# Will this change to a Trainium2 kernel pass its check?

The kernel runs 3 model parts in a row (tinystar, lstm, stablelm) on the 8 cores of one Trainium2 chip. It is written with Tile and Bass and kept as a source tree under src/, which a build step joins into one file. The check builds it, runs it in the instruction-level simulator with the race detector on, and compares the outputs with a reference. The source before the change passes.

## The change

~~~diff
--- a/src/common/consts.py
+++ b/src/common/consts.py
@@ -6,7 +6,7 @@
         nc = lanes.nc
         region = arena.region("const")
         self.ident = region.take("ident", [P, P], BF16)
-        self.ones = region.take("ones", [1, 2 * P], BF16)
+        self.ones = region.take("ones", [P, 2 * P], BF16)
         self.core = region.take("core_col", [P, 1], F32)
         self.minus_half = region.take("minus_half", [P, 1], F32)
         ident32 = self.ident32 = region.take("ident32", [P, P], F32)
--- a/src/duet.py
+++ b/src/duet.py
@@ -53,8 +53,8 @@
     def pieces(self):
         every = range(4)
         return (
-            (self.second_drive, self.pump(4), self.drive(1, every), self.turn(4)),
-            (self.drive(2, every), self.own_inputs, self.columns, self.turn(2)),
+            (self.second_drive, self.pump(3), self.drive(1, every), self.turn(4)),
+            (self.drive(2, every), self.own_inputs, self.columns, self.pump(2), self.turn(2)),
             (self.product(0), self.first_rows, self.turned_rows(0), self.turn(2), self.warm(7)),
             (self.statistics, self.drive(3, every)),
             (self.own_columns, self.pump(2), self.qkv(0), self.qkv(1), self.rotate),
--- a/src/lstm/load.py
+++ b/src/lstm/load.py
@@ -9,7 +9,7 @@
     return view[:, bass.ds(pid, 1)]
 def loads(ins, c, p):
     bias = ins["lstm_b_in"].rearrange("(o g c u) -> o g c u", o=1, g=4, c=8)
-    b_in = Load(p.b_in, *((p.b_in[:, q * P:(q + 1) * P], bias[:, q, bass.ds(c.pid, 1), :].rearrange("o c u -> o (c u)")) for q in range(4)))
+    b_in = Load(p.b_in, *((p.b_in[0:1, q * P:(q + 1) * P], bias[:, q, bass.ds(c.pid, 1), :].rearrange("o c u -> o (c u)")) for q in range(4)))
     c0 = own(c.pid, ins["lstm_c0"].rearrange("b (c u) -> b c u", c=8)).rearrange("b c u -> b (c u)")
     b_row = own(c.pid, ins["lstm_b_o"].rearrange("(o c n) -> o c n", o=1, c=8)).rearrange("o c n -> o (c n)")
     w_own = own(c.pid, ins["lstm_w_o"].rearrange("(k p) (c u) -> p c k u", p=P, c=8)).rearrange("p c k u -> p (c k) u")
--- a/src/lstm/plan.py
+++ b/src/lstm/plan.py
@@ -23,12 +23,13 @@
         self.y0 = arena.region("act", skip=46080).take("y0", [P, FT * P], BF16)
         const = arena.region("const", skip=11 * 1024)
         self.w_own = const.take("ls_w_own", [P, KT, P], BF16)
-        self.b_in = const.take("ls_b_in", [1, 4 * P], BF16)
+        self.b_in = const.take("ls_b_in", [P, 4 * P], BF16)
         self.b_own = const.take("ls_b_own", [P, 1], F32)
         raw = arena.region("raw")
         self.w_in = raw.take("ls_w_in", [P, KT, 4 * P], BF16)
         self.w_back = raw.take("ls_w_back", [P, KT, 4 * P], BF16)
-        self.h0 = [arena.region("ring", skip=(8 + 9 * i) * 1024).take(f"ls_h0{i}", [SEQS, HID // 2], BF16) for i in range(2)]
+        keys = arena.region("keys", skip=60 * 1024 + P)
+        self.h0 = [keys.take(f"ls_h0{i}", [SEQS, HID // 2], BF16) for i in range(2)]
         late = arena.region("ring", skip=62 * 1024)
         self.c0 = late.take("ls_c0", [SEQS, P], BF16)
         self.b_row = late.take("ls_b_row", [1, P], BF16)
--- a/src/schedule.py
+++ b/src/schedule.py
@@ -28,13 +28,12 @@
     for i, slot in ((0, 5), (2, 2), (4, 3), (6, 4)):
         for load in values[i:i + 2]:
             load.over(slots[slot])
-    w_back, w_in, h0a, h0b, c0, *rest = lstm_load.loads(ins, c, ls)
-    for slot, loads in ((0, (h0a, *w_q)), (1, (h0b, *w_k)), (6, (c0, *w_v))):
+    w_back, w_in, h0a, h0b, c0, b_row, b_in, w_own = lstm_load.loads(ins, c, ls)
+    for slot, loads in ((0, w_q), (1, w_k), (6, (c0, *w_v))):
         for load in loads:
             load.over(slots[slot])
-    (w_up, *rest_1), early = second[3:], second[:3]
-    return [*first, *early, *keys[:2], w_up, *keys[2:10], *rest_1, *values[:2], w_back, w_in, *keys[10:], *w_v, c0, *rest, *w_q, h0a, *w_k, h0b,
-            *values[2:12], *w_o, *values[12:]]
+    return [*first, *second[:3], w_back, w_in, h0a, h0b, b_in, w_own, *keys[:2], second[3], *keys[2:4], *second[4:], *keys[4:7], c0, b_row,
+            *keys[7:15], *values[:2], *w_v, *w_q, *w_k, *values[2:4], keys[15], *values[4:12], *w_o, *values[12:]]
 def run(tc, ins, outs):
     nc = tc.nc
     arena, lanes = Arena(nc), Lanes(tc, DMAS)
@@ -49,6 +48,6 @@
     buffers = [*(t[:] for t in (*ts.kvall, *ts.htx, ts.partx, *ls.xt, *ls.state, sl.x, *sl.mixall, *sl.y2all)), *outputs.buffers()]
     with Exchange(tc, SENDS, buffers) as exchange:
         hand_over = lambda s, ready: lstm_start.turned(s, arena, c, ls, ready)
-        tinystar.run(lanes, arena, c, ts, stream, exchange, ins, vectors, ls.y0, hand_over, keys)
+        tinystar.run(lanes, arena, c, ts, stream, exchange, ins, vectors, (ls.b_in, sl.bias), ls.y0, hand_over, keys)
         Duet(lanes, arena, c, ls, sl, keys, stream, exchange, ins, vectors).run(outputs)
 
--- a/src/stablelm/load.py
+++ b/src/stablelm/load.py
@@ -7,7 +7,7 @@
     for n, name in enumerate(("stablelm_g_a", "stablelm_b_a")):
         s.load(lane, p.rows[n * KT:(n + 1) * KT, :], ins[name].rearrange("(r p) -> r p", p=P), engine=act)
     for n, name in enumerate(("stablelm_b_q", "stablelm_b_k", "stablelm_b_v")):
-        s.load(lane, p.bias[:, n * OWN:(n + 1) * OWN], ins[name].rearrange("(o n) -> o n", o=1), engine=act)
+        s.load(lane, p.bias[0:1, n * OWN:(n + 1) * OWN], ins[name].rearrange("(o n) -> o n", o=1), engine=act)
     for n, name in enumerate(("stablelm_cos", "stablelm_cos", "stablelm_sin", "stablelm_sin")):
         s.load(lane, p.cs16[:, n, :], ins[name][0:1, :].partition_broadcast(P).rearrange("p o n -> p (o n)"), engine=act)
     s.done(lane, p.rows, p.bias, p.cs16)
--- a/src/stablelm/plan.py
+++ b/src/stablelm/plan.py
@@ -7,7 +7,7 @@
         const = arena.region("const", skip=14 * KB + 512)
         self.rows = const.take("sl_rows", [2 * KT, P], BF16)
         self.vec = const.take("sl_vec", [P, 2 * KT], F32)
-        self.bias = const.take("sl_bias", [1, 3 * OWN], BF16)
+        self.bias = const.take("sl_bias", [P, 3 * OWN], BF16)
         self.cs16 = const.take("sl_cs16", [P, 4, ROT], BF16)
         self.cs = const.take("sl_cs", [P, 4, ROT], F32)
         self.stack = const.take("sl_stack", [P, OWN // HEADS], BF16)
--- a/src/tinystar/layers.py
+++ b/src/tinystar/layers.py
@@ -1,18 +1,18 @@
 from src.tinystar import attend, ffn, project, start
 from src.tinystar.config import E, LAYERS
-def run(lanes, arena, c, p, stream, exchange, ins, vectors, y, tail, keys):
-    gap = start.run(lanes, arena, c, p, stream, ins, vectors)
+def run(lanes, arena, c, p, stream, exchange, ins, vectors, rows, y, tail, keys):
+    gap = start.run(lanes, arena, c, p, stream, ins, vectors, (*p.rows, *rows))
     for l in range(LAYERS):
         project.run(lanes, arena, c, p, l, stream, 0, keys if l else None)
         exchange.gather(p.kvall[l][:], p.kv[:])
         if l == 0:
-            start.later(lanes, arena, c, p, stream, 7, ins, gap, vectors)
-        attend.run(lanes, arena, c, p, l, stream, (3, 14)[l])
+            start.later(lanes, arena, c, p, stream, 14, ins, gap, vectors)
+        attend.run(lanes, arena, c, p, l, stream, (2, 14)[l])
         if l == 0:
             start.second_vectors(lanes, arena, c, p)
             lanes.nc.gpsimd.memset(p.qt[E:E + 1, :, :], 0.0)
         if l == 0:
-            ffn.run(lanes, arena, c, p, l, stream, exchange, (9, 2, 3))
+            ffn.run(lanes, arena, c, p, l, stream, exchange, (3, 2, 4))
         else:
-            ffn.run(lanes, arena, c, p, l, stream, exchange, (3, 5, 0), y, tail, lambda s: keys.turn(s, 14))
+            ffn.run(lanes, arena, c, p, l, stream, exchange, (2, 4, 0), y, tail, lambda s: keys.turn(s, 14))
 
--- a/src/tinystar/plan.py
+++ b/src/tinystar/plan.py
@@ -37,7 +37,7 @@
         late = arena.region("act", skip=43904)
         assert act.at <= late.at
         self.maskt = late.take("ts_maskt", [P, 2, P], BF16)
-        self.rows = [const.take(f"ts_rows{l}", [1, 2 * D], BF16) for l in range(LAYERS)]
+        self.rows = [const.take(f"ts_rows{l}", [P, 2 * D], BF16) for l in range(LAYERS)]
         self.vrows = [const.take(f"ts_vrows{l}", [VECTORS - B_Q, P], BF16) for l in range(LAYERS)]
         self.vec16 = [const.take(f"ts_vec16{l}", [P, G_M], BF16) for l in range(LAYERS)]
         self.other16 = [const.take(f"ts_other16{l}", [P, B_Q - G_M], BF16) for l in range(LAYERS)]
--- a/src/tinystar/start.py
+++ b/src/tinystar/start.py
@@ -26,10 +26,12 @@
     s.done(s.dve, gap, p.mask, c.core)
     s.done(s.act, p.maskt, arena.pairs[3])
     s.done(s.pe, arena.pairs[3])
-def run(lanes, arena, c, p, stream, ins, vectors):
+def run(lanes, arena, c, p, stream, ins, vectors, rows):
     nc = lanes.nc
     gap = arena.region("act", skip=36 * 1024).take("gap", [P, 2 * P], F32)
     gaps(nc, gap)
+    for t in rows:
+        nc.gpsimd.memset(t[:], 0.0)
     with Section(lanes, "start") as s:
         load.first_vectors(s, ins, p, 0, vectors, nc.scalar)
         stream.pump(s, 2)
~~~

## Review

The diff moves the two ls_h0 tiles from region ring to region keys at skip 60 * 1024 + P and widens ls_b_in from one partition to P. This look, taken from the hunk in src/lstm/plan.py, asks which tiles and regions that plan places and in which order.

~~~text
$ cat -n src/lstm/plan.py | sed -n '1,60p'
1	from src.common.types import BF16, F32, P
2	from src.lstm.config import AHEAD, FT, HID, KT, PER, SEQS, STEPS
3	class Plan:
4	    def inputs(self, n, k):
5	        src = self.xt[0] if n == 0 else self.xt[1]
6	        return src[:].rearrange("p r (n f b) -> p n f r b", f=FT, b=PER)[:, max(n - 1, 0), k]
7	    def __init__(self, arena):
8	        early = arena.region("act", skip=3072)
9	        self.xt = [early.take(f"ls_xt{i}", [P, 8, n * FT * PER], BF16) for i, n in enumerate(AHEAD)]
10	        act = arena.region("act", skip=12 * 1024)
11	        self.state = [act.take(f"ls_state{i}", [P, 2, KT, SEQS], BF16) for i in range(4)]
12	        h0t = act.at
13	        self.h0t = act.take("ls_h0t", [P, KT, SEQS], BF16)
14	        self.xown = arena.place("ls_xown", [P, STEPS, SEQS], BF16, h0t)
15	        act = arena.region("act", skip=36 * 1024)
16	        self.send = [act.take(f"ls_send{i}", [P, SEQS], BF16) for i in range(2)]
17	        self.cell = [act.take(f"ls_cell{i}", [P, SEQS], F32) for i in range(2)]
18	        self.gate = act.take("ls_gate", [P, 4, SEQS], F32)
19	        self.prod = act.take("ls_prod", [P, 2, SEQS], F32)
20	        self.xsend = act.take("ls_xsend", [P, STEPS, FT, PER], BF16)
21	        self.yt = act.take("ls_yt", [P, 2, SEQS], BF16)
22	        self.y1 = [act.take(f"ls_y1{i}", [SEQS, 2, P], BF16) for i in range(4)]
23	        self.y0 = arena.region("act", skip=46080).take("y0", [P, FT * P], BF16)
24	        const = arena.region("const", skip=11 * 1024)
25	        self.w_own = const.take("ls_w_own", [P, KT, P], BF16)
26	        self.b_in = const.take("ls_b_in", [1, 4 * P], BF16)
27	        self.b_own = const.take("ls_b_own", [P, 1], F32)
28	        raw = arena.region("raw")
29	        self.w_in = raw.take("ls_w_in", [P, KT, 4 * P], BF16)
30	        self.w_back = raw.take("ls_w_back", [P, KT, 4 * P], BF16)
31	        self.h0 = [arena.region("ring", skip=(8 + 9 * i) * 1024).take(f"ls_h0{i}", [SEQS, HID // 2], BF16) for i in range(2)]
32	        late = arena.region("ring", skip=62 * 1024)
33	        self.c0 = late.take("ls_c0", [SEQS, P], BF16)
34	        self.b_row = late.take("ls_b_row", [1, P], BF16)
35	        self.first = late.take("ls_first", [P, P], BF16)
~~~

The plan places ls_b_in at const after ls_w_own from skip 11 * 1024, the old ls_h0 tiles in ring, and ls_w_in and ls_w_back at raw. The names arena.region and take in these lines lead to the arena. This look asks what size each region has, how take advances per partition, and whether a limit is asserted.

~~~text
$ cat -n src/common/arena.py | sed -n '1,60p'
1	from src.common.types import BF16, F32, P, U8
2	KB = 1024
3	SIZES = {F32: 4, BF16: 2, U8: 1}
4	REGIONS = {
5	    "const": (0, 17 * KB),
6	    "act": (17 * KB, 47616),
7	    "ring": (17 * KB + 47616, 63 * KB),
8	    "raw": (80 * KB + 47616, 16 * KB),
9	    "keys": (96 * KB + 47616, 64 * KB + 128),
10	}
11	END = 160 * KB + 47616 + 128
12	class Region:
13	    def __init__(self, arena, name, start, size):
14	        self.arena, self.name, self.at, self.end = arena, name, start, start + size
15	    def take(self, name, shape, dtype):
16	        size = SIZES[dtype]
17	        for n in shape[1:]:
18	            size *= n
19	        at = self.at
20	        self.at += -(-size // 32) * 32
21	        assert self.at <= self.end, f"{name} ends {self.at - self.end} bytes behind region {self.name}"
22	        return self.arena.place(name, shape, dtype, at)
23	class Arena:
24	    def __init__(self, nc):
25	        self.nc = nc
26	        self.base = -(-nc.sbuf_base // 32) * 32
27	        self.slab = nc.alloc_sbuf_tensor("arena", [P, END + 32], U8)
28	        self.pairs = [nc.alloc_psum_tensor(f"banks{2 * i}{2 * i + 1}", [P, 1024], F32) for i in range(4)]
29	    def place(self, name, shape, dtype, at):
30	        return self.nc.alloc_sbuf_tensor_at(name, list(shape), dtype, offset=self.base + at)
31	    def region(self, name, skip=0):
32	        start, size = REGIONS[name]
33	        return Region(self, name, start + skip, size - skip)
34	    def bank(self, i, n=1):
35	        first = i % 2 * 512
36	        return self.pairs[i // 2][:, first:first + 512 * n]
37	    def bank16(self, i, n=1):
38	        return self.bank(i, n).bitcast(BF16)
~~~

The arena lines give keys 64 * KB + 128 bytes, counted per partition, so skip 60 * 1024 + P leaves exactly 4 KB for the two ls_h0 tiles, and a one-row shape takes the same bytes as a P-row one. The schedule hunk reorders the loads and drops the over on h0a. This look asks how slots, keys and loads are assembled there.

~~~text
$ cat -n src/schedule.py | sed -n '1,56p'
1	from src.common.arena import Arena
2	from src.common.consts import Consts
3	from src.common.exchange import Exchange
4	from src.common.order import Lanes
5	from src.common.stream import RING, Stream
6	from src.duet import Duet
7	from src.outputs import Outputs
8	from src.lstm import load as lstm_load
9	from src.lstm import start as lstm_start
10	from src.lstm.config import STEPS
11	from src.lstm.plan import Plan as LstmPlan
12	from src.stablelm import load as stablelm_load
13	from src.stablelm.keys import Keys
14	from src.stablelm.plan import Plan as StablelmPlan
15	from src.tinystar import layers as tinystar
16	from src.tinystar import load as tinystar_load
17	from src.tinystar.plan import Plan as TinystarPlan
18	SENDS = 2 + 2 * 2 + 2 + STEPS + 1 + 1 + STEPS // 2 + 2 + 2
19	DMAS = RING + 4
20	def all_loads(ins, c, ts, ls, sl):
21	    first, second = tinystar_load.loads(ins, ts, 0), tinystar_load.loads(ins, ts, 1)
22	    keys = stablelm_load.cache(sl.raw, ins["stablelm_k_past"])
23	    values = stablelm_load.cache(sl.values, ins["stablelm_v_past"])
24	    w_q, w_k, w_v, w_o = stablelm_load.weights(ins, sl)
25	    slots = ts.slots.tensors
26	    for i, load in enumerate(values[12:]):
27	        load.over(sl.keys[i])
28	    for i, slot in ((0, 5), (2, 2), (4, 3), (6, 4)):
29	        for load in values[i:i + 2]:
30	            load.over(slots[slot])
31	    w_back, w_in, h0a, h0b, c0, *rest = lstm_load.loads(ins, c, ls)
32	    for slot, loads in ((0, (h0a, *w_q)), (1, (h0b, *w_k)), (6, (c0, *w_v))):
33	        for load in loads:
34	            load.over(slots[slot])
35	    (w_up, *rest_1), early = second[3:], second[:3]
36	    return [*first, *early, *keys[:2], w_up, *keys[2:10], *rest_1, *values[:2], w_back, w_in, *keys[10:], *w_v, c0, *rest, *w_q, h0a, *w_k, h0b,
37	            *values[2:12], *w_o, *values[12:]]
38	def run(tc, ins, outs):
39	    nc = tc.nc
40	    arena, lanes = Arena(nc), Lanes(tc, DMAS)
41	    ts, ls, sl = TinystarPlan(arena), LstmPlan(arena), StablelmPlan(arena)
42	    stream = Stream(lanes)
43	    def first(s, c):
44	        tinystar_load.first(s, ins, c, ts, lanes.dma())
45	    c = Consts(lanes, arena, first)
46	    outputs = Outputs(nc, outs, c.pid)
47	    stream.add(all_loads(ins, c, ts, ls, sl))
48	    keys, vectors = Keys(sl), lanes.dma()
49	    buffers = [*(t[:] for t in (*ts.kvall, *ts.htx, ts.partx, *ls.xt, *ls.state, sl.x, *sl.mixall, *sl.y2all)), *outputs.buffers()]
50	    with Exchange(tc, SENDS, buffers) as exchange:
51	        hand_over = lambda s, ready: lstm_start.turned(s, arena, c, ls, ready)
52	        tinystar.run(lanes, arena, c, ts, stream, exchange, ins, vectors, ls.y0, hand_over, keys)
53	        Duet(lanes, arena, c, ls, sl, keys, stream, exchange, ins, vectors).run(outputs)
~~~

The schedule lines show sl.keys as the tiles that values[12:] load over, and sl.raw as the destination of the sixteen key loads. The names sl.keys, sl.raw and sl.bias lead to src/stablelm/plan.py, which the diff also edits. This look asks who else lies in keys past 60 KB + 128 bytes and in const from 14 KB + 512.

~~~text
$ cat -n src/stablelm/plan.py | sed -n '1,60p'
1	from src.common.types import BF16, F32, P
2	from src.stablelm.config import BATCH, CHUNK, GROUPS, HALF, HEADS, KT, OWN, PER, ROT, RUN
3	KB = 1024
4	VALUES = (("ring", 45 * KB), ("ring", 18 * KB), ("ring", 27 * KB), ("ring", 36 * KB), ("raw", 0), ("ring", 0), ("keys", 0), ("keys", 8 * KB))
5	class Plan:
6	    def __init__(self, arena):
7	        const = arena.region("const", skip=14 * KB + 512)
8	        self.rows = const.take("sl_rows", [2 * KT, P], BF16)
9	        self.vec = const.take("sl_vec", [P, 2 * KT], F32)
10	        self.bias = const.take("sl_bias", [1, 3 * OWN], BF16)
11	        self.cs16 = const.take("sl_cs16", [P, 4, ROT], BF16)
12	        self.cs = const.take("sl_cs", [P, 4, ROT], F32)
13	        self.stack = const.take("sl_stack", [P, OWN // HEADS], BF16)
14	        self.place = const.take("sl_place", [P, PER], F32)
15	        self.quarter = const.take("sl_quarter", [P, GROUPS], F32)
16	        self.w = [arena.region("ring", skip=skip * KB).take(f"sl_w{n}", [P, KT, OWN], BF16) for n, skip in (("q", 0), ("k", 9), ("v", 54))]
17	        self.w_o = arena.region("ring", skip=9 * KB).take("sl_w_o", [P, KT, OWN], BF16)
18	        keys = arena.region("keys")
19	        self.keys = [keys.take(f"sl_k{i}", [P, CHUNK, P, 2], BF16) for i in range(BATCH // CHUNK)]
20	        keys = arena.region("keys", skip=P)
21	        self.raw = [keys.take(f"sl_raw{i}", [P, CHUNK, RUN], BF16) for i in range(BATCH // CHUNK)]
22	        places = [(name, skip + at) for name, skip in VALUES for at in (0, 4 * KB)]
23	        self.values = [arena.region(name, skip=skip).take(f"sl_v{i}", [P, CHUNK, RUN], BF16) for i, (name, skip) in enumerate(places)]
24	        early = arena.region("act")
25	        self.x = early.take("sl_x", [P, 8, P], BF16)
26	        self.xown = early.take("sl_xown", [P, OWN], BF16)
27	        self.st = early.take("sl_st", [P, 2, 6], F32)
28	        self.mv = early.take("sl_mv", [P, 2], F32)
29	        self.rstd = early.take("sl_rstd", [P, 1], F32)
30	        self.stat = early.take("sl_stat", [P, 8, GROUPS], F32)
31	        self.ht = arena.region("act", skip=26112).take("sl_ht", [P, KT, P], BF16)
32	        early = arena.region("act", skip=26112 + 4 * KB)
33	        self.qkv = early.take("sl_qkv", [P, 3 * OWN], F32)
34	        self.rot = early.take("sl_rot", [P, 2, 8 * 2 * ROT], F32)
35	        self.qd = early.take("sl_qd", [P, OWN], BF16)
36	        self.qx = early.take("sl_qx", [P, 2, HEADS, BATCH], BF16)
37	        assert early.at <= arena.region("act", skip=36 * KB).at
38	        late = arena.region("act", skip=8 * KB)
39	        self.y2all = [late.take(f"sl_y2all{i}", [P, 8, OWN], BF16) for i in range(2)]
40	        self.xn = arena.region("act", skip=43904).take("sl_xn", [P, HALF], BF16)
41	        dead = arena.region("const", skip=2 * KB)
42	        self.scores = dead.take("sl_scores", [P, GROUPS, P], F32)
43	        self.back = dead.take("sl_back", [P, GROUPS, P], BF16)
44	        self.weights = dead.take("sl_weights", [P, GROUPS, P], BF16)
45	        self.px = [dead.take(f"sl_px{g}", [P, 2, 8, PER], BF16) for g in range(GROUPS)]
46	        self.conv = dead.take("sl_conv", [P, 2, P], F32)
47	        assert dead.at <= arena.region("const", skip=11 * KB).at
48	        late = arena.region("act", skip=16 * KB)
49	        self.m1 = late.take("sl_m1", [P, HEADS, P], BF16)
50	        self.mix32 = late.take("sl_mix32", [P, OWN], F32)
51	        self.mixb = late.take("sl_mixb", [P, OWN], BF16)
52	        self.mixt = [late.take(f"sl_mixt{i}", [P, 2, P // 2], BF16) for i in range(2)]
53	        self.y2 = [late.take(f"sl_y2{i}", [P, OWN], BF16) for i in range(2)]
54	        late = arena.region("act", skip=3 * KB)
55	        self.mixall = [late.take(f"sl_mixall{i}", [P, 8, 2, P // 2], BF16) for i in range(2)]
~~~

The plan answers that sl_raw15 starts at P + 15 * 4 KB, the first byte of the new ls_h00, and sl_k15 covers it too. Hazards: the keys[15] load over ls_h0 before its read, pump counts, the memset of row tiles against row loads, const size. This look, from Stream and over in the schedule, asks where over, pump and turn are called.

~~~text
$ grep -rnE 'def (over|pump|add|cache|loads|turn|turned|done|load|grow|use|wait|need|ready|section|put|get|__enter__|__exit__|__init__|claim|hold|after|take)\b|\.pump\(|\.over\(|\.turn\(|class |h0\[|\.h0\b' src
src/duet.py:7:class Duet:
src/duet.py:8:    def __init__(self, lanes, arena, c, ls, sl, keys, stream, exchange, ins, vectors):
src/duet.py:12:    def turn(self, n):
src/duet.py:13:        return lambda s: self.keys.turn(s, n)
src/duet.py:14:    def pump(self, n):
src/duet.py:15:        return lambda s: self.stream.pump(s, n)
src/duet.py:56:            (self.second_drive, self.pump(4), self.drive(1, every), self.turn(4)),
src/duet.py:57:            (self.drive(2, every), self.own_inputs, self.columns, self.turn(2)),
src/duet.py:58:            (self.product(0), self.first_rows, self.turned_rows(0), self.turn(2), self.warm(7)),
src/duet.py:60:            (self.own_columns, self.pump(2), self.qkv(0), self.qkv(1), self.rotate),
src/duet.py:61:            (self.product(1), self.queries, self.decode.prepare, self.pump(4), self.scores(0), self.turned_rows(1)),
src/duet.py:62:            (self.pump(4), self.scores(1), self.scores(2), self.rows(0, 1), self.weigh(0), self.weigh(1)),
src/duet.py:80:            self.keys.turn(s, 6)
src/outputs.py:4:class Outputs:
src/outputs.py:5:    def __init__(self, nc, outs, pid):
src/tinystar/layers.py:17:            ffn.run(lanes, arena, c, p, l, stream, exchange, (3, 5, 0), y, tail, lambda s: keys.turn(s, 14))
src/tinystar/start.py:24:    n = moves.turn(s, c, ps, [p.mask[:, j * P:(j + 1) * P] for j in range(2)])
src/tinystar/start.py:35:        stream.pump(s, 2)
src/tinystar/start.py:56:        stream.pump(s, loads)
src/tinystar/start.py:65:class Arrived:
src/tinystar/project.py:12:        n = norm.turn(s, c, 6 + h, ps, [p.xn[:, k::KT] for k in ks], ready)
src/tinystar/project.py:63:        stream.pump(s, loads)
src/tinystar/project.py:65:            keys.turn(s, 4)
src/tinystar/plan.py:4:class Plan:
src/tinystar/plan.py:5:    def __init__(self, arena):
src/tinystar/ffn.py:71:        stream.pump(s, loads[0])
src/tinystar/ffn.py:96:        stream.pump(s, loads[1])
src/tinystar/ffn.py:109:        stream.pump(s, loads[2])
src/tinystar/attend.py:9:class Attend:
src/tinystar/attend.py:10:    def __init__(self, s, arena, c, p, l):
src/tinystar/attend.py:16:    def claim(self, *banks):
src/tinystar/attend.py:31:        n = moves.turn(s, self.c, ps, [p.vrow[high, j, :] for j in range(JT)], high)
src/tinystar/attend.py:66:    def turn(self, g, unit):
src/tinystar/attend.py:134:        stream.pump(s, loads)
src/tinystar/attend.py:155:                a.turn(g, unit)
src/tinystar/load.py:53:def loads(ins, p, l):
src/schedule.py:27:        load.over(sl.keys[i])
src/schedule.py:30:            load.over(slots[slot])
src/schedule.py:34:            load.over(slots[slot])
src/common/norm.py:20:def turn(s, c, bank, ps, tiles, ready):
(105 lines in all)
~~~

That listing gave the pump and turn sites of duet.py, start.py, ffn.py, attend.py and project.py, but stopped at 40 of 105 lines before Stream. The schedule imports Stream from src/common/stream.py. This look asks what over does to a load, in which order pump issues loads, and which tile or semaphore each waits for.

~~~text
$ cat -n src/common/stream.py | sed -n '1,80p'
1	RING, RUN = 10, 512
2	def split(out, in_, n):
3	    return [(out[:, i:i + n], in_[:, i:i + n]) for i in range(0, out.shape[1], n)]
4	class Load:
5	    def __init__(self, tensor, *copies, run=None):
6	        self.tensor, self.copies, self.names, self.run = tensor, copies, [tensor.name], run
7	    def over(self, *tensors):
8	        self.names += [t.name for t in tensors]
9	        return self
10	class Slots:
11	    def __init__(self, tensors):
12	        self.tensors, self.put, self.got = tensors, 0, 0
13	    def free(self, s, *tensors):
14	        s.hand(s.pe, *tensors)
15	        for t in tensors:
16	            s.give(t.name, s.pe)
17	    def load(self, view):
18	        self.put += 1
19	        t = self.tensors[(self.put - 1) % len(self.tensors)]
20	        return Load(t, *split(t[:], view, 1), run=RUN)
21	    def halves(self, low, high):
22	        load = self.load(low)
23	        half = load.tensor.shape[0] // 2
24	        return Load(load.tensor, *split(load.tensor[0:half], low, 1), *split(load.tensor[half:], high, 1), run=RUN)
25	    def take(self):
26	        self.got += 1
27	        return self.tensors[(self.got - 1) % len(self.tensors)]
28	class Stream:
29	    def __init__(self, lanes):
30	        self.lanes = lanes
31	        self.rings = [lanes.dma() for i in range(RING)]
32	        self.loads, self.sent = [], 0
33	    def add(self, loads):
34	        self.loads += loads
35	    def pump(self, s, n=1):
36	        for load in self.loads[self.sent:self.sent + n]:
37	            lane = self.rings[self.sent % RING]
38	            s.sp.wait(lane, lane.n)
39	            s.claim(s.sp, *load.names)
40	            for out, in_ in load.copies:
41	                s.load(lane, out, in_, run=load.run)
42	            s.hand(lane, load.tensor)
43	            s.arrivals.setdefault(load.tensor.name, []).append((lane, lane.n))
44	            self.sent += 1
~~~

Stream answers that pump waits for the last count of its ring lane and claims only load.names, so the claim for the load of sl_raw15 names no ls_h0 tile unless cache adds it. The call lstm_start.turned in the schedule leads to src/lstm/start.py. This look asks where ls_h0 is read, by which engine, and what that hands on.

~~~text
$ cat -n src/lstm/start.py | sed -n '1,60p'
1	from src.common import moves
2	from src.common.types import P
3	from src.lstm import cell
4	from src.lstm.config import AHEAD, FIRST_I, KT, PER, SEQS
5	def turned(s, arena, c, p, ready):
6	    out = p.xsend[:].rearrange("p s f b -> p f s b")
7	    for h, (lane, first, n) in enumerate(((s.act, 0, 4), (s.dve, 4, 2))):
8	        s.pe.wait(s.dve, ready[h])
9	        ps = arena.bank16(6 + h)[:, 0:n * P]
10	        k = moves.turn(s, c, ps, [p.y0[:, f * P:(f + 1) * P] for f in range(first, first + n)])
11	        src = ps.rearrange("p (f i) -> p f i", i=P)[:, :, FIRST_I:].rearrange("p f (s b) -> p f s b", b=PER)
12	        moves.copy_after(s, lane, out[:, first:first + n], src, (s.pe, k))
13	        s.hand(lane, p.xsend)
14	        s.done(lane, arena.pairs[3])
15	    s.done(s.dve, p.y0)
16	    s.done(s.pe, p.y0, c.ident, arena.pairs[3])
17	def send_inputs(p, exchange):
18	    first = 0
19	    for xt, n in zip(p.xt, AHEAD):
20	        exchange.gather(xt[:], p.xsend[:, first:first + n].rearrange("p n f b -> p (n f b)"))
21	        first += n
22	def start_state(s, arena, c, p):
23	    nc = s.lanes.nc
24	    ps = arena.bank16(4)
25	    n = moves.turn(s, c, ps, [p.h0[k // 4][:, k % 4 * P:(k % 4 + 1) * P] for k in range(KT)], slice(0, SEQS))
26	    by_core = lambda t: t.rearrange("p k (r b) -> p k r b", r=8)
27	    natural = lambda t: t.rearrange("p (k b r) -> p k r b", r=8, b=PER)
28	    moves.copy_after(s, s.dve, by_core(p.h0t[:]), natural(ps[:, 0:KT * SEQS]), (s.pe, n))
29	    s.hand(s.dve, p.h0t)
30	    ps = arena.bank16(5)
31	    nc.tensor.transpose(ps[:, 0:SEQS], p.c0[:], c.ident[0:SEQS, 0:SEQS])
32	    n = s.pe.mark(nc.tensor.transpose(ps[:, SEQS:SEQS + 1], p.b_row[:], c.ident[0:1, 0:1]))
33	    moves.copy_after(s, s.act, by_core(p.cell[0][:].unsqueeze(1)), natural(ps[:, 0:SEQS]), (s.pe, n))
34	    moves.copy(s, s.act, p.b_own[:], ps[:, SEQS:SEQS + 1])
35	    cell.fold(s, p)
36	    s.done(s.pe, *p.h0, p.c0, p.b_row, c.ident, arena.pairs[2])
37	    s.done(s.dve, arena.pairs[2])
38	    s.done(s.act, p.cell[0], p.b_own, arena.pairs[2])
~~~

Line 25 of src/lstm/start.py has the tensor engine read both ls_h0 tiles in start_state, and line 36 marks them done only there. The duet hunk shows pieces with their pumps and turns. This look asks where in src/duet.py start_state stands relative to the pumps that may issue keys[15] and the turns that write sl_k15.

~~~text
$ cat -n src/duet.py | sed -n '1,80p'
1	from src.common import norm
2	from src.common.order import Section
3	from src.common.types import Act
4	from src.common.warm import warm
5	from src.lstm import cell, project, start, steps
6	from src.stablelm import attend, heads, load, output
7	class Duet:
8	    def __init__(self, lanes, arena, c, ls, sl, keys, stream, exchange, ins, vectors):
9	        self.lanes, self.arena, self.c, self.ls, self.sl, self.stream, self.exchange = lanes, arena, c, ls, sl, stream, exchange
10	        self.keys, self.decode = keys, attend.Decode(lanes.nc, arena, c, sl)
11	        self.own, self.vectors, self.ins = lanes.dma(), vectors, ins
12	    def turn(self, n):
13	        return lambda s: self.keys.turn(s, n)
14	    def pump(self, n):
15	        return lambda s: self.stream.pump(s, n)
16	    def drive(self, i, quarters, step=(0, 1)):
17	        return lambda s: cell.drive(s, self.arena, self.c, self.ls, i, quarters, step)
18	    def second_drive(self, s):
19	        self.drive(0, range(4), (1,))(s)
20	    def columns(self, s):
21	        load.columns(s, self.arena, self.c, self.sl, 4)
22	    def warm(self, n):
23	        def piece(s):
24	            warm(s, self.arena, 5, self.c.ident[:], self.ls.w_back[:, 0, :], n)
25	            s.done(s.pe, self.c.ident)
26	        return piece
27	    def own_inputs(self, s):
28	        project.own_columns(s, self.c, self.ls, s.dve)
29	    def product(self, i):
30	        return lambda s: project.product(s, self.arena, self.c, self.ls, i, 7)
31	    def turned_rows(self, i):
32	        return lambda s: project.turned(s, self.arena, self.c, self.ls, i, 7)
33	    def first_rows(self, s):
34	        project.first_rows(s, self.arena, self.c, self.ls, 6)
35	    def statistics(self, s):
36	        heads.statistics(s, self.sl)
37	    def own_columns(self, s):
38	        load.own_input(s, self.c, self.sl, self.own)
39	    def qkv(self, part):
40	        return lambda s: heads.project(s, self.arena, self.c, self.sl, part)
41	    def rotate(self, s):
42	        heads.rotate(s, self.sl)
43	    def queries(self, s):
44	        heads.spread(s, self.arena, self.c, self.sl, self.decode)
45	    def scores(self, g):
46	        return lambda s: self.decode.scores(s, g)
47	    def rows(self, *groups):
48	        return lambda s: self.decode.rows(s, *groups)
49	    def weigh(self, g):
50	        return lambda s: self.decode.weigh(s, g)
51	    def spread(self, g):
52	        return lambda s: self.decode.spread(s, g)
53	    def pieces(self):
54	        every = range(4)
55	        return (
56	            (self.second_drive, self.pump(4), self.drive(1, every), self.turn(4)),
57	            (self.drive(2, every), self.own_inputs, self.columns, self.turn(2)),
58	            (self.product(0), self.first_rows, self.turned_rows(0), self.turn(2), self.warm(7)),
59	            (self.statistics, self.drive(3, every)),
60	            (self.own_columns, self.pump(2), self.qkv(0), self.qkv(1), self.rotate),
61	            (self.product(1), self.queries, self.decode.prepare, self.pump(4), self.scores(0), self.turned_rows(1)),
62	            (self.pump(4), self.scores(1), self.scores(2), self.rows(0, 1), self.weigh(0), self.weigh(1)),
63	            (self.product(2), self.scores(3), self.turned_rows(2), self.rows(2, 3), self.weigh(2), self.weigh(3), self.spread(0),
64	             self.spread(1)),
65	        )
66	    def sends(self):
67	        ls, sl, gather = self.ls, self.sl, self.exchange.gather
68	        rows = lambda i: lambda: self.outputs.rows(self.exchange, ls, i)
69	        tokens, store = lambda: self.outputs.tokens(self.exchange, ls), self.outputs
70	        return ((), (tokens,), (lambda: gather(sl.x[:], ls.first[:]), store.store_tokens), (), (rows(0),), (),
71	                (rows(1), lambda: store.store_rows(0)), (rows(2),))
72	    def run(self, outputs):
73	        self.outputs = outputs
74	        lanes, arena, c, ls, sl = self.lanes, self.arena, self.c, self.ls, self.sl
75	        start.send_inputs(ls, self.exchange)
76	        with Section(lanes, "start_state") as s:
77	            start.start_state(s, arena, c, ls)
78	            c.table(s, Act.Exp)
79	            load.small(s, self.ins, sl, self.vectors)
80	            self.keys.turn(s, 6)
~~~

Line 77 of src/duet.py reads ls_h0 in section start_state, before the pieces that pump; the list has sixteen key loads whose last, keys[15], overwrites ls_h0. Whether sections order this depends on Section, imported from src/common/order.py. This look asks for the definition of Section.

~~~text
$ grep -rnE . src/common/order.py
1:class Lane:
2:    def __init__(self, engine, sem):
3:        self.engine, self.sem, self.n, self.seen = engine, sem, 0, {}
4:    def mark(self, inst, by=1):
5:        inst.then_inc(self.sem, by)
6:        self.n += by
7:        return self.n
8:    def wait(self, other, n):
9:        if n > self.seen.get(other, 0):
10:            self.engine.wait_ge(other.sem, n)
11:            self.seen[other] = n
12:    def wait_self(self):
13:        self.wait(self, self.n)
14:class Lanes:
15:    def __init__(self, tc, dmas):
16:        nc = tc.nc
17:        self.tc, self.nc = tc, nc
18:        self.spare = [tc.alloc_semaphore(f"dma{i}") for i in range(dmas)]
19:        self.pe = Lane(nc.tensor, tc.alloc_semaphore("lane_pe"))
20:        self.act = Lane(nc.scalar, tc.alloc_semaphore("lane_act"))
21:        self.dve = Lane(nc.vector, tc.alloc_semaphore("lane_dve"))
22:        self.pool = Lane(nc.gpsimd, tc.alloc_semaphore("lane_pool"))
23:        self.sp = Lane(nc.sync, None)
24:        self.dmas = []
25:    def dma(self):
26:        lane = Lane(None, self.spare.pop(0))
27:        self.dmas.append(lane)
28:        return lane
29:class Section:
30:    def __init__(self, lanes, name):
31:        self.lanes, self.name, self.keys, self.credits, self.arrivals = lanes, name, {}, {}, {}
32:        self.ends, self.hands, self.banks = {}, [], {}
33:        self.pe, self.act, self.dve, self.pool, self.sp = lanes.pe, lanes.act, lanes.dve, lanes.pool, lanes.sp
34:    def _all(self):
35:        return [self.pe, self.act, self.dve, self.pool, self.sp, *self.lanes.dmas]
36:    def __enter__(self):
37:        for lane in self._all():
38:            lane.n, lane.seen = 0, {}
39:        self.guard = self.lanes.tc.tile_critical(name=self.name, done=self.keys)
40:        self.guard.__enter__()
(76 lines in all)
~~~

Lines 29 to 40 show that a section resets all lane counts to zero and enters tc.tile_critical with a keys table; the definitions of claim, done and hand lie after line 40. This look asks whether leaving a section makes engines wait for each other, and whether claim orders a load against ls_h0.

~~~text
$ cat -n src/common/order.py | sed -n '40,76p'
40	        self.guard.__enter__()
41	        return self
42	    def done(self, lane, *tensors):
43	        self.banks.update({(lane, t.name): (lane.n, t) for t in tensors if t.name.startswith("banks")})
44	        self.ends.setdefault(lane, {}).update((t.name, t) for t in tensors if not t.name.startswith("banks"))
45	    def hand(self, lane, *tensors, skip=0):
46	        self.hands.append((lane, lane.n + skip, tensors))
47	    def alone(self, c, lane, *tensors):
48	        self.hand(lane, *tensors)
49	        lane.mark(lane.engine.copy(c.spark[:], c.minus_half[:]) if lane is self.act else lane.engine.engine_nop())
50	    def early(self, lane, *tensors):
51	        lane.engine.clobber_nop([lane.engine.lower_ap(t[:]) for t in tensors])
52	    def give(self, what, lane, n=None):
53	        self.credits.setdefault(what, []).append((lane, lane.n if n is None else n))
54	    def claim(self, lane, *what):
55	        for one in what:
56	            for other, n in self.credits.pop(one, ()):
57	                lane.wait(other, n)
58	    def arrived(self, lane, tensor):
59	        for dma, n in self.arrivals.get(tensor.name, ()):
60	            lane.wait(dma, n)
61	    def load(self, lane, out, in_, *tensors, engine=None, run=None):
62	        cap = {"max_dma_last_dim": run} if run else {}
63	        n = lane.mark((engine or self.lanes.nc.sync).dma_start(out=out, in_=in_, **cap), 16)
64	        if tensors:
65	            self.done(lane, *tensors)
66	        return n
67	    def __exit__(self, *args):
68	        if args[0] is None:
69	            for (lane, _), (n, bank) in self.banks.items():
70	                self.keys.setdefault((lane.sem, n), []).append(bank[:])
71	            for lane, n, tensors in self.hands:
72	                self.keys.setdefault((lane.sem, min(n, lane.n)), []).extend(t[:] for t in tensors)
73	            for lane in self._all():
74	                if lane.n:
75	                    self.keys.setdefault((lane.sem, lane.n), []).extend(t[:] for t in self.ends.get(lane, {}).values())
76	        return self.guard.__exit__(*args)
~~~

Order.py shows claims are by name inside one section; the order between sections likely comes from tile_critical with its done keys, by memory. If so, the number of loads before keys[15] decides, and the memset must precede row loads. This look, from load.first_vectors in the start.py hunk, asks for row loads and load counts.

~~~text
$ cat -n src/tinystar/load.py | sed -n '1,80p'
1	import concourse.bass as bass
2	from src.common.stream import Load
3	from src.common.types import P, Alu
4	from src.tinystar.config import B_A, B_KV, B_M, B_Q, B_UP, BLOCKS, D, E, G_A, G_M, HEADS, KT, SCALE
5	def first(s, ins, c, p, lane):
6	    view = ins["tinystar_x"].rearrange("(i c) d -> i c d", c=8)[:, bass.ds(c.pid, 1), :]
7	    return s.load(lane, p.tokens[:], view.rearrange("i c d -> i (c d)"), p.tokens)
8	def key_value_weights(ins, p, l):
9	    view = lambda name: ins[name][l, :, :].rearrange("(p k) n -> p k n", k=KT)
10	    return Load(p.wkv[l], (p.wkv[l][:, :, 0:E], view("tinystar_w_k")), (p.wkv[l][:, :, E:P], view("tinystar_w_v")))
11	def first_vectors(s, ins, p, l, lane, engine=None):
12	    load = lambda out, in_: s.load(lane, out, in_, engine=engine)
13	    for at, name in ((G_A, "g_a"), (B_A, "b_a")):
14	        load(p.vec16[l][:, at:at + KT], ins["tinystar_" + name][l, :].rearrange("(p k) -> p k", k=KT))
15	    heads = ins["tinystar_b_q"][l, :].rearrange("(h e) -> h e", e=E)
16	    for h, name in enumerate(("b_k", "b_v")):
17	        cols = slice(h * E, (h + 1) * E)
18	        load(p.vrows[l][0:HEADS, cols], heads)
19	        load(p.vrows[l][HEADS:HEADS + 1, cols], ins["tinystar_" + name][l:l + 1, :])
20	    s.done(lane, p.vrows[l], p.vec16[l])
21	def other_vectors(s, ins, p, l, lane):
22	    load = lambda out, in_: s.load(lane, out, in_)
23	    for at, name in ((G_M, "g_m"), (B_M, "b_m")):
24	        load(p.other16[l][:, at - G_M:at - G_M + KT], ins["tinystar_" + name][l, :].rearrange("(p k) -> p k", k=KT))
25	    up = ins["tinystar_b_up"][l, :].rearrange("(b p k) -> p b k", p=P, k=KT)
26	    load(p.other16[l][:, B_UP - G_M:].rearrange("p (b k) -> p b k", k=KT), up)
27	    for h, name in enumerate(("b_o", "b_down")):
28	        load(p.rows[l][0:1, h * D:(h + 1) * D], ins["tinystar_" + name][l:l + 1, :])
29	    s.done(lane, p.rows[l], p.other16[l])
30	def first_columns(s, arena, c, p, l, bank, lane):
31	    nc = s.lanes.nc
32	    n = HEADS + 1
33	    ps = arena.bank16(bank)[:, 0:n]
34	    s.pe.wait(lane, lane.n)
35	    k = s.pe.mark(nc.tensor.transpose(ps, p.vrows[l][:], c.ident[0:n, 0:n]))
36	    s.done(s.pe, p.vrows[l])
37	    s.dve.wait(lane, lane.n)
38	    s.dve.mark(nc.vector.tensor_copy(p.vec[l][:, 0:G_M], p.vec16[l][:]))
39	    s.dve.wait(s.pe, k)
40	    s.dve.mark(nc.vector.tensor_scalar(p.vec[l][:, B_Q:B_KV], ps[:, 0:HEADS], SCALE, None, Alu.mult))
41	    s.dve.mark(nc.vector.tensor_copy(p.vec[l][:, B_KV:B_KV + 1], ps[:, HEADS:n]))
42	    s.done(s.dve, p.vec[l], p.vec16[l])
43	def other_columns(s, p, l):
44	    s.dve.mark(s.lanes.nc.vector.tensor_copy(p.vec[l][:, G_M:B_Q], p.other16[l][:]))
45	    s.done(s.dve, p.vec[l], p.other16[l])
46	def blocks(ins, p, l):
47	    view = lambda name: ins[name][l, :, :].rearrange("(p k) n -> p k n", k=KT)
48	    up = view("tinystar_w_up")
49	    down = ins["tinystar_w_down"][l, :, :].rearrange("(b p k) n -> b p k n", p=P, k=KT)
50	    w_o = ins["tinystar_w_o"][l, :, :].rearrange("(u k e) n -> u e k n", u=2, e=E)
51	    loads = [p.slots.load(view("tinystar_w_q")), p.slots.halves(w_o[0], w_o[1])]
52	    return loads + [p.slots.load(up[:, :, b * D:(b + 1) * D]) for b in range(BLOCKS)] + [p.slots.load(down[b]) for b in range(BLOCKS)]
53	def loads(ins, p, l):
54	    return [key_value_weights(ins, p, l), *blocks(ins, p, l)]
~~~

Lines 27 and 28 load ts_rows in other_vectors to row 0 only; first_vectors never touches ts_rows. Lines 51 to 54 give 3 + 2 * BLOCKS loads per layer. Still open: TinyStar tiles in const, raw or keys under the earlier loads and memsets, BLOCKS, and partition counts of the ones matmuls. This look asks for those placements and uses.

~~~text
$ grep -rnE '\.ones\b|region\("(const|raw|keys)"|(const|raw|keys)\.take\(f?"ts_|arena\.place\(|BLOCKS.*=|\.rows\[l|\.bias\[|\.b_in\[|assert (const|raw|keys)|Slots\(' src
src/tinystar/config.py:5:BLOCKS = UT // KT
src/tinystar/plan.py:28:        self.htx = [arena.place(f"ts_htx{l}", [P, KT, P], BF16, at) for l, at in enumerate(wkv)]
src/tinystar/plan.py:29:        self.part, self.partx = (arena.place(f"ts_{name}", [P, D], BF16, pt + at) for name, at in (("part", 0), ("partx", 2048)))
src/tinystar/plan.py:35:        const = arena.region("const", skip=2048)
src/tinystar/plan.py:36:        self.mask = const.take("ts_mask", [P, 2 * P], BF16)
src/tinystar/plan.py:40:        self.rows = [const.take(f"ts_rows{l}", [1, 2 * D], BF16) for l in range(LAYERS)]
src/tinystar/plan.py:41:        self.vrows = [const.take(f"ts_vrows{l}", [VECTORS - B_Q, P], BF16) for l in range(LAYERS)]
src/tinystar/plan.py:42:        self.vec16 = [const.take(f"ts_vec16{l}", [P, G_M], BF16) for l in range(LAYERS)]
src/tinystar/plan.py:43:        self.other16 = [const.take(f"ts_other16{l}", [P, B_Q - G_M], BF16) for l in range(LAYERS)]
src/tinystar/plan.py:44:        self.vec = [const.take(f"ts_vec{l}", [P, VECTORS], F32) for l in range(LAYERS)]
src/tinystar/plan.py:46:        self.slots = Slots([ring.take(f"ts_w{i}", [P, 6, D], BF16) for i in range(7)])
src/tinystar/ffn.py:17:    out, bias = arena.bank(2 + h)[:, 0:part.stop - part.start], p.rows[l][:, row + part.start:row + part.stop]
src/tinystar/ffn.py:19:    return s.pe.mark(s.lanes.nc.tensor.matmul(out, lhsT=c.ones[:, 0:P], rhs=bias, start=False, stop=stop))
src/tinystar/ffn.py:72:        s.done(s.pe, p.mix, p.rows[l], c.ones, pairs[1], c.ident)
src/tinystar/ffn.py:93:        s.done(s.pe, p.ht, p.htx[l], *downs, p.hid, p.rows[l], c.ones, *pairs)
src/tinystar/ffn.py:110:        s.done(s.pe, p.hid, p.partx, p.rows[l], pairs[1], c.ident, c.ones)
src/tinystar/load.py:28:        load(p.rows[l][0:1, h * D:(h + 1) * D], ins["tinystar_" + name][l:l + 1, :])
src/tinystar/load.py:29:    s.done(lane, p.rows[l], p.other16[l])
src/common/arena.py:22:        return self.arena.place(name, shape, dtype, at)
src/common/consts.py:7:        region = arena.region("const")
src/common/consts.py:9:        self.ones = region.take("ones", [1, 2 * P], BF16)
src/common/consts.py:23:            s.dve.mark(nc.vector.memset(self.ones[:], 1.0))
src/common/consts.py:30:            s.done(s.dve, self.ident, self.ones, self.minus_half, ident32)
src/lstm/cell.py:20:            last = nc.tensor.matmul(out, lhsT=p.b_in[:, q * P:(q + 1) * P], rhs=c.ones[:, 0:SEQS], start=False, stop=False, skip_group_check=True)
src/lstm/cell.py:22:    s.done(s.pe, p.w_in, p.b_in, *(p.xt[min(2 * i + t, 1)] for t in steps), c.ones, arena.pairs[i % 2])
src/lstm/plan.py:14:        self.xown = arena.place("ls_xown", [P, STEPS, SEQS], BF16, h0t)
src/lstm/plan.py:24:        const = arena.region("const", skip=11 * 1024)
src/lstm/plan.py:28:        raw = arena.region("raw")
src/lstm/load.py:12:    b_in = Load(p.b_in, *((p.b_in[:, q * P:(q + 1) * P], bias[:, q, bass.ds(c.pid, 1), :].rearrange("o c u -> o (c u)")) for q in range(4)))
src/stablelm/plan.py:7:        const = arena.region("const", skip=14 * KB + 512)
src/stablelm/plan.py:18:        keys = arena.region("keys")
src/stablelm/plan.py:20:        keys = arena.region("keys", skip=P)
src/stablelm/plan.py:41:        dead = arena.region("const", skip=2 * KB)
src/stablelm/plan.py:47:        assert dead.at <= arena.region("const", skip=11 * KB).at
src/stablelm/load.py:10:        s.load(lane, p.bias[:, n * OWN:(n + 1) * OWN], ins[name].rearrange("(o n) -> o n", o=1), engine=act)
src/stablelm/heads.py:35:    k = s.pe.mark(nc.tensor.matmul(ps, lhsT=c.ones[:, 0:P], rhs=p.bias[:, cols], start=False, stop=True))
src/stablelm/heads.py:41:    s.done(s.pe, p.w[n], p.bias, c.ones, arena.pairs[3])
~~~

The last result puts no TinyStar tile in raw or keys by a direct region name, starts TinyStar const at 2048, and shows ones used beside ts_rows, ls_b_in and sl_bias, each widened. BLOCKS has no printed value. Still open: when layer 0 frees slot 0, now reloaded possibly in start.later.

## Verdict

1. The change widens ones and the bias rows to P partitions, zeroes the rows, moves ls_h0 into keys, and reorders loads and pumps.
2. Partition counts: ffn.py:19, cell.py:20 and heads.py:35 pair ones with ts_rows, ls_b_in and sl_bias, all widened. arena.py:15-20 counts bytes per partition, so no offset moves. Zero rows add nothing.
3. Memset: the hunk puts it before section start; tinystar/load.py:11-20 loads no ts_rows there, and lines 27-28 later fill row 0 only.
4. Heaviest risk: ls_h00 starts at 60 KB + 128 in keys, exactly where sl_raw15 starts; the old ring places were separate. start.py:25 reads ls_h0 in start_state (duet.py:76-77). Claims go by name inside a section (order.py:54-57), so pump's claim for keys[15] names no ls_h0 tile unless cache adds it; start.py:36 marks it done for later sections. Likely Tile orders overlaps across sections, as ls_w_in and sl_v8 at raw 0 already need.
5. Position: BLOCKS and the weight lists were not printed. If two blocks and two loads per weight, as the pump totals suggest, 47 loads precede keys[15], and pumps before the pieces send 2+14+2+3+2+4+14+2+4 = 47. keys[15] then likely opens the first piece's pump(3), after start_state and before the likely chunk 15 turn.
6. Open: w_o of layer 1 likely loads slot 0 in start.later instead of attend; the reader of w_q was not read. Likely project frees it.
Outcome: likely passes.

Forecast: passes.

## The check

~~~text
tile_stack_tinystar_lstm_stablelm.py: 35 modules, 1681 lines
Relative error of output 0 in the simulator: 4.581e-03
Relative error of output 1 in the simulator: 4.905e-03
Relative error of output 2 in the simulator: 5.984e-03
1 passed
~~~

## What the pass rests on

The check passed, so the order around sl_raw15 and ls_h0 held. The printed lines did not give BLOCKS, which config.py:5 sets as UT // KT. The patch needs the exact load count ahead of keys[15]. This look asks for the constants in src/tinystar/config.py.

~~~text
$ grep -rnE = src/tinystar/config.py
1:LAYERS = 2
2:TOKENS, D, HEADS, E, FFN = 1024, 768, 12, 64, 3072
3:KT = D // 128
4:UT = FFN // 2 // 128
5:BLOCKS = UT // KT
6:EPS = 1e-5
7:SCALE = 0.125
8:NEG = -1e30
9:JT = 8
10:PARTS = (slice(0, 512), slice(512, D))
11:GROUPS, PER = 3, 4
12:ROWS = 32
13:G_A, B_A, G_M, B_M, B_UP, B_Q, B_KV = 0, 6, 12, 18, 24, 36, 48
14:VECTORS = 49
~~~

The position of keys[15] also depends on the number of loads in w_q, w_k and w_v, which the schedule takes from stablelm_load.weights; those counts were not in any printed line. This look asks how many Load objects weights and cache return in src/stablelm/load.py.

~~~text
$ cat -n src/stablelm/load.py | sed -n '1,60p'
1	import concourse.bass as bass
2	from src.common.stream import Load, split
3	from src.common.types import P, Alu
4	from src.stablelm.config import CHUNK, E, GROUPS, KT, OWN, PER
5	def small(s, ins, p, lane):
6	    act = s.lanes.nc.scalar
7	    for n, name in enumerate(("stablelm_g_a", "stablelm_b_a")):
8	        s.load(lane, p.rows[n * KT:(n + 1) * KT, :], ins[name].rearrange("(r p) -> r p", p=P), engine=act)
9	    for n, name in enumerate(("stablelm_b_q", "stablelm_b_k", "stablelm_b_v")):
10	        s.load(lane, p.bias[0:1, n * OWN:(n + 1) * OWN], ins[name].rearrange("(o n) -> o n", o=1), engine=act)
11	    for n, name in enumerate(("stablelm_cos", "stablelm_cos", "stablelm_sin", "stablelm_sin")):
12	        s.load(lane, p.cs16[:, n, :], ins[name][0:1, :].partition_broadcast(P).rearrange("p o n -> p (o n)"), engine=act)
13	    s.done(lane, p.rows, p.bias, p.cs16)
14	def columns(s, arena, c, p, bank):
15	    nc, n = s.lanes.nc, 2 * KT
16	    ps = arena.bank16(bank)[:, 0:n]
17	    k = s.pe.mark(nc.tensor.transpose(ps, p.rows[:], c.ident[0:n, 0:n]))
18	    s.dve.mark(nc.vector.tensor_copy(p.cs[:], p.cs16[:]))
19	    for h in range(2):
20	        rows = slice(h * E, (h + 1) * E)
21	        s.dve.mark(nc.vector.tensor_copy(p.stack[rows, :], c.ident[rows, rows]))
22	    s.dve.mark(nc.vector.memset(p.quarter[:], 0.0))
23	    s.dve.wait_self()
24	    s.dve.mark(nc.vector.tensor_scalar(p.cs[:, 2, :], p.cs[:, 2, :], -1.0, None, Alu.mult))
25	    for g in range(GROUPS):
26	        rows = slice(g * PER, (g + 1) * PER)
27	        s.dve.mark(nc.vector.tensor_copy(p.place[rows, :], c.ident[rows, rows]))
28	        s.dve.mark(nc.vector.memset(p.quarter[rows, g:g + 1], 1.0))
29	    s.dve.wait(s.pe, k)
30	    s.dve.mark(nc.vector.tensor_copy(p.vec[:], ps))
31	    s.done(s.pe, p.rows, arena.pairs[bank // 2])
32	    s.done(s.dve, p.vec, p.cs, p.cs16, p.stack, p.place, p.quarter, c.ident, arena.pairs[bank // 2])
33	def cache(tensors, src):
34	    view = lambda b: src[b:b + CHUNK].rearrange("b h (hi lo) e -> (h hi) b (lo e)", lo=4)
35	    return [Load(t, *split(t[:], view(CHUNK * i), 2)) for i, t in enumerate(tensors)]
36	def weights(ins, p):
37	    view = lambda name, ks: ins["stablelm_w_" + name].rearrange("(k p) n -> p k n", p=P)[:, ks]
38	    halves = (slice(0, KT // 2), slice(KT // 2, KT))
39	    return [[Load(t, *split(t[:, ks], view(name, ks), 2)) for ks in halves] for t, name in zip((*p.w, p.w_o), "qkvo")]
40	def own_input(s, c, p, lane):
41	    src = p.x[:].rearrange("b (q r) n -> b q (r n)", r=2)[:, bass.ds(c.pid % 4, 1), :]
42	    s.load(lane, p.xown[:], src.rearrange("b q n -> b (q n)"), p.xown, p.x)
~~~

UT is 12 and KT is 6, so BLOCKS is 2 and each layer has 7 loads; line 39 gives two loads per weight. That fixes 47 loads ahead of keys[15], and 47 loads pumped before the pieces. This trial moves keys[15] two places earlier and asks whether start_state then reads ls_h0 after sl_raw15 overwrote it.

The safety rests on keys[15] being load 48: 47 loads are pumped through ffn of layer 1, so it is issued in the first piece, after start_state has read ls_h0. It overwrites the same bytes, as sl_raw15 starts where ls_h00 does. With keys[15] ahead of values[2:4] it becomes load 46 and is issued in that ffn's last pump of four loads. Then the transposes at src/lstm/start.py:25 should read bytes last written through sl_raw15.

~~~diff
--- a/src/schedule.py
+++ b/src/schedule.py
@@ -33,7 +33,7 @@
         for load in loads:
             load.over(slots[slot])
     return [*first, *second[:3], w_back, w_in, h0a, h0b, b_in, w_own, *keys[:2], second[3], *keys[2:4], *second[4:], *keys[4:7], c0, b_row,
-            *keys[7:15], *values[:2], *w_v, *w_q, *w_k, *values[2:4], keys[15], *values[4:12], *w_o, *values[12:]]
+            *keys[7:15], *values[:2], *w_v, *w_q, *w_k, keys[15], *values[2:12], *w_o, *values[12:]]
 def run(tc, ins, outs):
     nc = tc.nc
     arena, lanes = Arena(nc), Lanes(tc, DMAS)
~~~

Bad read: the simulator should stop in start_state at the transpose of ls_h00 or ls_h01 with a message that its bytes are potentially conflicting with sl_raw15; likely no race and no deadlock is named.

~~~text
tile_stack_tinystar_lstm_stablelm.py: 35 modules, 1681 lines
Relative error of output 0 in the simulator: 4.581e-03
Relative error of output 1 in the simulator: 1.092e-01
Relative error of output 2 in the simulator: 2.336e-01
E   AssertionError: relative error 1.092413e-01 > 2e-2 in output 1
E   assert 0.10924130942742935 < 0.02
1 failed
~~~

## Why

In the passing version sl_raw15 starts at the same byte of region keys as ls_h00, and the transposes at src/lstm/start.py:25 read ls_h0 in start_state. keys[15] is load 48 and 47 loads are pumped before Duet's pieces, so the first piece's pump(3) issues it after start_state. As load 46 it went out in layer 1's ffn, and the errors of outputs 1 and 2 rose to 1.092e-01 and 2.336e-01. That patch also moved values[3] into the first piece, so the run does not strictly isolate the overwrite.

The try's forecast slipped: it named a bad-read message, but the run reached the comparison and failed on output 1.

Outputs matched where no load pumped between the ls_h0 loads and start_state wrote ls_h0's bytes, and failed where keys[15], placed over those bytes, was pumped in between.

Read before the verdict: src/lstm/plan.py:1-60, src/common/arena.py:1-60, src/schedule.py:1-56, src/stablelm/plan.py:1-60, src/common/stream.py:1-80, src/lstm/start.py:1-60, src/duet.py:1-80, src/common/order.py:40-76, src/tinystar/load.py:1-80.
